# Will this change to a Trainium2 kernel pass its check?

The kernel runs 3 model parts in a row (whispd, granmoe, helium) on the 8 cores of one Trainium2 chip. It is written with Tile and Bass and kept as a source tree under src/, which a build step joins into one file. The check builds it, runs it in the instruction-level simulator with the race detector on, and compares the outputs with a reference. The source before the change passes.

## The change

~~~diff
--- a/src/common/stream.py
+++ b/src/common/stream.py
@@ -1,6 +1,6 @@
 RING = 8
 class Load:
-    def __init__(self, name, dst, src, after=(), ahead=5):
+    def __init__(self, name, dst, src, after=(), ahead=RING):
         self.name, self.dst, self.src, self.after, self.ahead = name, dst, src, after, ahead
 def slot(k, i):
     return k.sem(f"stream.{i % RING}")
--- a/src/granmoe/experts.py
+++ b/src/granmoe/experts.py
@@ -52,6 +52,7 @@
 def emit(k, index):
     order = tokens.ORDER
     products(k, 0, order, index)
+    fold.expert(k, 1, index)
     hidden(k, 0)
     for e in range(1, EXPERTS):
         products(k, e, order[:4], index)
--- a/src/granmoe/loads.py
+++ b/src/granmoe/loads.py
@@ -1,9 +1,12 @@
+from src.common.exchange import WITHIN
 from src.common.stream import Load
 from src.granmoe.config import BLOCKS, EXPERTS
+from src.whispd.handover import ARRIVED
 def vectors(k):
     gain = k.ins["granmoe_g_m"]
     rows = [(k.t.moe_gain_in[:, s : s + n], gain[f : f + 128 * n].rearrange("(p c) -> p c", c=n)) for s, f, n in BLOCKS]
     return rows + [(k.t.gates[:], k.ins["granmoe_gates"][:, :])]
+GATES = {"wu0.2": (("heads2", WITHIN), ("heads2.left", WITHIN)), "wu1.0": (("y0", ARRIVED),)}
 def block(slot):
     return slot // 2 * 2
 def weights(k):
@@ -16,6 +19,7 @@
                 out += [Load(f"{short}{e}.{s + c}", dst[:, s + c : s + c + 2, :], rows[:, c : c + 2, :]) for c in range(0, n, 2)]
         rows, dst = k.ins["granmoe_w_down"][e].rearrange("(p c) n -> p c n", c=4), getattr(k.t, f"wd{e}")
         out += [Load(f"wd{e}.{c}", dst[:, c, :], rows[:, c, :]) for c in range(4)]
-    first = next(i for i, load in enumerate(out) if load.name.startswith("wg1"))
-    return out[:first], out[first:]
+    for load in out:
+        load.after = GATES.get(load.name, ())
+    return out
 
--- a/src/schedule.py
+++ b/src/schedule.py
@@ -10,8 +10,7 @@
 from src.whispd import biases, cross_attn, cross_kv, cross_q, handover, loads, mlp, norms, out_proj, qkv, self_attn
 NORM = 18
 def emit(k):
-    early, late = granmoe_loads.weights(k)
-    every = loads.weights(k) + early + helium_loads.caches(k) + late + helium_loads.weights(k)
+    every = loads.weights(k) + granmoe_loads.weights(k) + helium_loads.caches(k) + helium_loads.weights(k)
     index = {load.name: i for i, load in enumerate(every)}
     enter(k, every)
     whispd(k, index)
@@ -107,7 +106,6 @@
     mlp.seed(k)
     warm.spin(k, 36, bank=3)
     granmoe_tokens.gain(k)
-    fold.expert(k, 0, index)
     consts.emit_folds(k)
     cache.rotation(k)
     out_proj.project(k, "heads2", index, "wco", t.mix_all2)
@@ -120,13 +118,11 @@
     tables.logs(k)
     mlp.down(k, index)
     handover.scatter(k)
-    fold.expert(k, 1, index)
+    fold.expert(k, 0, index)
     handover.emit(k)
 def granmoe(k, index):
     cache.zeros(k)
     exchange.blank_elsewhere(k, k.t.y0_rest, k.t.y1, k.t.y2)
-    for n in range(3):
-        cache.keys(k, n, index)
     granmoe_tokens.turned(k)
     granmoe_tokens.factor(k)
     tables.silu(k)
@@ -135,9 +131,11 @@
     combine.part(k)
 def helium(k, index):
     tables.logs(k)
-    warm.spin(k, 16, bank=3)
     combine.scatter_helium(k)
+    cache.keys(k, 0, index)
+    cache.keys(k, 1, index)
     combine.gather_helium(k)
+    cache.keys(k, 2, index)
     warm.spin(k, 16, bank=4)
     helium_tokens.emit(k)
     combine.scattered(k)
--- a/src/whispd/loads.py
+++ b/src/whispd/loads.py
@@ -1,4 +1,5 @@
-from src.common.stream import Load
+from src.common.exchange import WITHIN
+from src.common.stream import RING, Load
 from src.common.vectors import as_row, by_partition
 from src.whispd import config as c
 GAINS = {"g_a": c.GAIN_A, "b_a": c.BIAS_A, "g_c": c.GAIN_C, "b_c": c.BIAS_C, "g_m": c.GAIN_M, "b_m": c.BIAS_M}
@@ -19,14 +20,18 @@
     return [vector(k, v) for v in GROUPS[name]]
 def below_x(k):
     return [(k.t.x[96:97, i, :], as_row(k.ins["whispd_b_o"][:])) for i in range(2)]
-def _rows(k, dst, name, pieces=1):
+def _rows(k, dst, name, pieces=1, aheads=(), after=()):
     w, src, n = getattr(k.t, dst), k.ins["whispd_" + name].rearrange("(p c) n -> p c n", c=6), 6 // pieces
-    return [Load(f"{dst}.{i}", w[:, n * i : n * i + n, :], src[:, n * i : n * i + n, :], ahead=6 if pieces == 6 else 5) for i in range(pieces)]
+    out = [Load(f"{dst}.{i}", w[:, n * i : n * i + n, :], src[:, n * i : n * i + n, :]) for i in range(pieces)]
+    for load, ahead in zip(out, aheads):
+        load.ahead = ahead
+    out[0].after = after
+    return out
 def weights(k):
     mem = k.ins["whispd_mem"].rearrange("(p i) d -> p i d", p=128)
     mem = [Load(f"mem.{a}", k.t.mem[:, a:b, :], mem[:, a:b, :]) for a, b in ((0, 1), (1, 3), (3, 6))]
     down = k.ins["whispd_w_down"].rearrange("(m p) n -> p m n", p=128)
-    down = [Load(f"wdown.{m}", k.t.wdown[:, m, :], down[:, m, :], ahead=6) for m in range(6)]
+    down = [Load(f"wdown.{m}", k.t.wdown[:, m, :], down[:, m, :], ahead=3 if m < 3 else RING) for m in range(6)]
     return [
         Load("x", k.t.x[0:96], k.ins["whispd_x"].rearrange("(p r) d -> r p d", p=2)),
         mem[0],
@@ -38,9 +43,9 @@
         *_rows(k, "wv", "w_v"),
         mem[2],
         *_rows(k, "wo", "w_o", 6),
-        *_rows(k, "wcq", "w_cq"),
-        *_rows(k, "wco", "w_co", 6),
-        *_rows(k, "wup", "w_up", 6),
+        *_rows(k, "wcq", "w_cq", after=(("heads", WITHIN), ("heads.left", WITHIN))),
+        *_rows(k, "wco", "w_co", 6, (5,) * 6),
+        *_rows(k, "wup", "w_up", 6, (5, 5, 5, 5, 3, 3)),
         *down,
     ]
 
~~~

## Review

The change alters Load.ahead, adds after gates, moves fold.expert and cache.keys, and merges the early and late weight lists. How does src/common/stream.py place the loads, their slots, and their waits?

~~~text
$ cat -n src/common/stream.py | sed -n '1,80p'
1	RING = 8
2	class Load:
3	    def __init__(self, name, dst, src, after=(), ahead=5):
4	        self.name, self.dst, self.src, self.after, self.ahead = name, dst, src, after, ahead
5	def slot(k, i):
6	    return k.sem(f"stream.{i % RING}")
7	def complete(k, engine, i):
8	    engine.wait_ge(slot(k, i), 16 * (i // RING + 1))
9	def issue(k, loads, first=0, end=None):
10	    for i, load in list(enumerate(loads))[first:end]:
11	        for name, count in load.after:
12	            k.sp.wait_ge(k.sem(name), count)
13	        for before in sorted({i - load.ahead, i - RING}):
14	            if before >= 0:
15	                complete(k, k.sp, before)
16	        k.sp.dma_start(out=load.dst, in_=load.src).then_inc(slot(k, i), 16)
17	def need(k, engine, index, name):
18	    complete(k, engine, index[name])
~~~

src/common/stream.py lines 13 to 16 show that load i waits on SP for loads i-ahead and i-8. The change reorders calls in src/schedule.py. What is the emission order before the change?

~~~text
$ cat -n src/schedule.py | sed -n '1,80p'
1	from src.common import consts, exchange, stream, tables, vectors, warm
2	from src.common.order import wait
3	from src.granmoe import combine, experts, fold
4	from src.granmoe import loads as granmoe_loads
5	from src.granmoe import tokens as granmoe_tokens
6	from src.helium import attend, cache, output
7	from src.helium import loads as helium_loads
8	from src.helium import qkv as helium_qkv
9	from src.helium import tokens as helium_tokens
10	from src.whispd import biases, cross_attn, cross_kv, cross_q, handover, loads, mlp, norms, out_proj, qkv, self_attn
11	NORM = 18
12	def emit(k):
13	    early, late = granmoe_loads.weights(k)
14	    every = loads.weights(k) + early + helium_loads.caches(k) + late + helium_loads.weights(k)
15	    index = {load.name: i for i, load in enumerate(every)}
16	    enter(k, every)
17	    whispd(k, index)
18	    granmoe(k, index)
19	    helium(k, index)
20	    settle(k)
21	def enter(k, every):
22	    stream.issue(k, every, 0, 1)
23	    vectors.fetch(k, k.sp, "gain", loads.group(k, "gain"))
24	    stream.issue(k, every, 1)
25	    tables.logs(k)
26	    k.locate()
27	    vectors.fetch(k, k.pool, "keys", loads.group(k, "keys"))
28	    consts.emit(k)
29	    consts.below_keys(k, 0, 3)
30	    vectors.fetch(k, k.pool, "values", loads.group(k, "values"))
31	    vectors.fetch(k, k.pool, "out", loads.below_x(k))
32	    exchange.meet(k)
33	    for name in ("cross", "mlp"):
34	        vectors.fetch(k, k.pool, name, loads.group(k, name))
35	    vectors.fetch(k, k.pool, "granmoe", granmoe_loads.vectors(k))
36	    vectors.fetch(k, k.pool, "helium", helium_loads.vectors(k))
37	def whispd(k, index):
38	    self_attention(k, index)
39	    cross_attention(k, index)
40	    feed_forward(k, index)
41	def self_attention(k, index):
42	    t = k.t
43	    wait(k, k.pe, ("consts.pool", 1), ("consts.dve", 2))
44	    warm.spin(k, 30, bank=3)
45	    norms.statistics(k, index)
46	    norms.normalize(k)
47	    cross_kv.turned(k, 0, index)
48	    cross_kv.lifted(k, 0)
49	    norms.first_gains(k)
50	    qkv.seed(k)
51	    biases.keys(k)
52	    norms.turn_in(k)
53	    cross_kv.product_keys(k, 0, index)
54	    cross_kv.keys_copied(k, 0)
55	    consts.below_keys(k, 3, 8)
56	    cross_kv.product_values(k, 0, index)
57	    cross_kv.values_copied(k, 0)
58	    qkv.queries(k, index)
59	    qkv.keys(k, index)
60	    cross_kv.turned(k, 1, index)
61	    cross_kv.lifted(k, 1)
62	    self_attn.scores(k)
63	    self_attn.maxima(k)
64	    consts.below_keys(k, 8, 12)
65	    qkv.values(k, index)
66	    self_attn.rows(k)
67	    biases.values(k)
68	    self_attn.shift(k)
69	    self_attn.mix(k)
70	    cross_kv.product_keys(k, 1, index)
71	    self_attn.turned(k)
72	    cross_kv.keys_copied(k, 1)
73	    out_proj.gather(k, "heads", t.mix_t, t.mix_all, ("self.dve", 7))
74	    source_tiles(k, index)
75	    out_proj.project(k, "heads", index, "wo", t.mix_all)
76	def source_tiles(k, index):
77	    for i in range(1, 4):
78	        cross_kv.turned(k, i + 1, index)
79	        cross_kv.lifted(k, i + 1)
80	        if i > 1:
~~~

The second half of src/schedule.py holds the lines that the change moves. What stands between the old and the new places of fold.expert and cache.keys?

~~~text
$ cat -n src/schedule.py | sed -n '81,160p'
81	            cross_kv.product_keys(k, i, index)
82	            cross_kv.keys_copied(k, i)
83	        cross_kv.product_values(k, i, index)
84	        cross_kv.values_copied(k, i)
85	    cross_kv.turned(k, 5, index)
86	    cross_kv.lifted(k, 5)
87	    cross_kv.piece(k, 0)
88	    out_proj.seed_x(k, index)
89	    cross_q.seed(k)
90	    norms.other_gains(k)
91	def cross_attention(k, index):
92	    t = k.t
93	    cross_kv.product_keys(k, 4, index)
94	    cross_kv.product_values(k, 4, index)
95	    cross_kv.product_keys(k, 5, index)
96	    norms.before_cross(k)
97	    cross_kv.keys_copied(k, 4)
98	    cross_kv.keys_copied(k, 5)
99	    cross_kv.values_copied(k, 4)
100	    cross_kv.product_values(k, 5, index)
101	    cross_kv.values_copied(k, 5)
102	    cross_q.emit(k, index)
103	    cross_kv.piece(k, 1)
104	    cross_attn.emit(k, lambda: out_proj.seed_bias(k))
105	    cross_attn.finish(k)
106	    out_proj.gather(k, "heads2", t.mix_t2, t.mix_all2, ("cross.mix_t", 1))
107	    mlp.seed(k)
108	    warm.spin(k, 36, bank=3)
109	    granmoe_tokens.gain(k)
110	    fold.expert(k, 0, index)
111	    consts.emit_folds(k)
112	    cache.rotation(k)
113	    out_proj.project(k, "heads2", index, "wco", t.mix_all2)
114	def feed_forward(k, index):
115	    warm.spin(k, NORM, bank=3)
116	    norms.before_mlp(k)
117	    tables.gelu(k)
118	    mlp.up(k, index)
119	    mlp.quarter(k)
120	    tables.logs(k)
121	    mlp.down(k, index)
122	    handover.scatter(k)
123	    fold.expert(k, 1, index)
124	    handover.emit(k)
125	def granmoe(k, index):
126	    cache.zeros(k)
127	    exchange.blank_elsewhere(k, k.t.y0_rest, k.t.y1, k.t.y2)
128	    for n in range(3):
129	        cache.keys(k, n, index)
130	    granmoe_tokens.turned(k)
131	    granmoe_tokens.factor(k)
132	    tables.silu(k)
133	    granmoe_tokens.eighth(k)
134	    experts.emit(k, index)
135	    combine.part(k)
136	def helium(k, index):
137	    tables.logs(k)
138	    warm.spin(k, 16, bank=3)
139	    combine.scatter_helium(k)
140	    combine.gather_helium(k)
141	    warm.spin(k, 16, bank=4)
142	    helium_tokens.emit(k)
143	    combine.scattered(k)
144	    helium_qkv.project(k, index)
145	    helium_qkv.rotate(k)
146	    attend.scores(k)
147	    attend.soft(k)
148	    attend.turned(k)
149	    attend.mix(k, index)
150	    combine.output(k)
151	    output.residual(k)
152	    warm.spin(k, 12, bank=7)
153	    output.emit(k, index)
154	def settle(k):
155	    exchange.landed(k, k.pool, "meet")
156	    within = exchange.WITHIN
157	    sent = {"meet": 16, "heads": within, "kv.in0": 16, "kv.in1": 16, "heads2": within, "slices": within, "x2_in": 16, "x2": 16, "y1_in": 16, "mix_h": 16, "y1": 8}
158	    exchange.left(k, k.pool, *sent.items())
159	    exchange.left_by_some(k, "y0", 2 * within, handover.READERS)
160	    exchange.left_by_some(k, "y0_rest", 8, handover.OTHERS)
~~~

The fold.expert calls of experts 0 and 1 are moved. Which buffers and semaphores does a fold use on which engine?

~~~text
$ cat -n src/granmoe/fold.py | sed -n '1,40p'
1	from src.common.kinds import ADD, FN, MUL
2	from src.common.order import wait
3	from src.common.stream import need
4	from src.granmoe.loads import block
5	REPEAT = 6
6	def expert(k, e, index):
7	    t = k.t
8	    for m, w in enumerate(("wg", "wu")):
9	        rows = getattr(t, f"{w}{e}")
10	        need(k, k.act, index, f"{w}{e}.{block(REPEAT)}")
11	        need(k, k.dve, index, f"{w}{e}.{block(0)}")
12	        for c in (0, 1):
13	            n = 4 * e + 2 * m + c
14	            gain = lambda slot: t.moe_gain[:, slot : slot + 1]
15	            wait(k, k.act, ("moe.fd", max(n - 1, 0)), ("moe.gain", 1))
16	            k.act.activation(out=t.repeat[:, n % 2, :], in_=rows[:, REPEAT + c, :], func=FN.Copy, scale=gain(REPEAT + c)).then_inc(k.sem("moe.fa"), 1)
17	            wait(k, k.dve, ("moe.fa", n + 1), ("moe.gain", 1))
18	            k.dve.scalar_tensor_tensor(out=rows[:, c, :], in0=rows[:, c, :], scalar=gain(c), in1=t.repeat[:, n % 2, :], op0=MUL, op1=ADD).then_inc(k.sem("moe.fd"), 1)
~~~

The change adds fold.expert(k, 1, index) after the first products. What stands around it in src/granmoe/experts.py?

~~~text
$ cat -n src/granmoe/experts.py | sed -n '1,75p'
1	from src.common import exchange
2	from src.common.kinds import FN, MUL
3	from src.common.matmul import chain
4	from src.common.order import wait
5	from src.common.stream import need
6	from src.common.transpose import turn
7	from src.granmoe import fold, tokens
8	from src.granmoe.config import EXPERTS
9	from src.granmoe.loads import block
10	def products(k, e, slots, index):
11	    t, ring, order = k.t, e % 2, tokens.ORDER
12	    seen = {(w, block(slot)) for w in ("wg", "wu") for slot in order[: order.index(slots[0])]}
13	    for slot in slots:
14	        if e == 0:
15	            wait(k, k.pe, ("cache.copied", 1), ("cache.copied_dve", 2))
16	            tokens.ready(k, k.pe, slot)
17	        if slot == 0:
18	            wait(k, k.pe, ("moe.fd", 4 * e + 4))
19	        for w, bank, done, used in (("wg", 4, "moe.g", "moe.silu"), ("wu", 6, "moe.u", "moe.hid")):
20	            if slot == order[0] and e >= 2:
21	                wait(k, k.pe, (used, e - 1))
22	            if (w, block(slot)) not in seen:
23	                need(k, k.pe, index, f"{w}{e}.{block(slot)}")
24	                seen.add((w, block(slot)))
25	            last = k.pe.matmul(k.ps[bank + ring][:, :], lhsT=t.h_m[:, slot, :], rhs=getattr(t, f"{w}{e}")[:, slot, :], start=slot == order[0], stop=slot == order[-1], skip_group_check=True)
26	            if slot == order[-1]:
27	                last.then_inc(k.sem(done), 1)
28	def hidden(k, e):
29	    t, ring = k.t, e % 2
30	    wait(k, k.act, ("moe.g", e + 1), ("moe.hid", max(e - 1, 0)), ("moe.rs", 2))
31	    k.act.activation(out=t.silu[:, ring, :], in_=k.ps[4 + ring][:, :], func=FN.Silu, scale=t.moe_rstd[:, 0:1]).then_inc(k.sem("moe.silu"), 1)
32	    wait(k, k.dve, ("moe.u", e + 1), ("moe.silu", e + 1), ("moe.t", max(e - 1, 0)), ("moe.gated", 1))
33	    k.dve.scalar_tensor_tensor(out=t.hidden[:, ring, :], in0=k.ps[6 + ring][:, :], scalar=t.gated[:, e : e + 1], in1=t.silu[:, ring, :], op0=MUL, op1=MUL).then_inc(k.sem("moe.hid"), 1)
34	def turned(k, e):
35	    t, ring = k.t, e % 2
36	    wait(k, k.pe, ("moe.hid", e + 1), ("moe.hid_t", max(e - 1, 0)))
37	    turn(k.pe, [(k.pb[2 + ring][:, 128 * c : 128 * c + 128], t.hidden[:, ring, c:512:4]) for c in range(4)], t.ident).then_inc(k.sem("moe.t"), 1)
38	    wait(k, k.dve, ("moe.t", e + 1))
39	    if e == 0:
40	        exchange.left(k, k.dve, *((name, exchange.WITHIN) for name in ("slices", "heads", "heads2")))
41	    k.dve.tensor_copy(out=t.hidden_t[:, ring], in_=k.pb[2 + ring][:, 0:512].rearrange("f (c t) -> f c t", c=4)).then_inc(k.sem("moe.hid_t"), 1)
42	def down(k, e, index):
43	    t = k.t
44	    wait(k, k.pe, ("moe.hid_t", e + 1))
45	    for n in (0, 1):
46	        for c in range(4):
47	            if n == 0:
48	                need(k, k.pe, index, f"wd{e}.{c}")
49	            last = chain(k.pe, k.ps[n][:, :], [(t.hidden_t[:, e % 2, c, :], getattr(t, f"wd{e}")[:, c, 512 * n : 512 * n + 512])], opens=e == 0 and c == 0)
50	        if e == EXPERTS - 1:
51	            last.then_inc(k.sem("moe.y"), 1)
52	def emit(k, index):
53	    order = tokens.ORDER
54	    products(k, 0, order, index)
55	    hidden(k, 0)
56	    for e in range(1, EXPERTS):
57	        products(k, e, order[:4], index)
58	        turned(k, e - 1)
59	        if e < 3:
60	            fold.expert(k, e + 1, index)
61	        products(k, e, order[4:], index)
62	        hidden(k, e)
63	        down(k, e - 1, index)
64	    turned(k, EXPERTS - 1)
65	    down(k, EXPERTS - 1, index)
~~~

The change moves cache.keys behind the experts. What does src/helium/cache.py read, write and count?

~~~text
$ cat -n src/helium/cache.py | sed -n '1,70p'
1	from src.common.kinds import ADD, FREE, MUL
2	from src.common.order import wait
3	from src.common.stream import need
4	from src.common.transpose import turn
5	from src.helium.config import E
6	GROUP = 8
7	def zeros(k):
8	    wait(k, k.pool, ("mlp.down", 2))
9	    for i, (tensor, value) in enumerate(((k.t.q_sparse, 0.0), (k.t.ones_all, 1.0))):
10	        wait(k, k.pool, ("cache.zero", i))
11	        k.pool.memset(tensor[:], value).then_inc(k.sem("cache.zero"), 1)
12	def rotation(k):
13	    t, dve, d = k.t, k.dve, k.sem("rot.dve")
14	    even, odd = slice(0, 127, 2), slice(1, 128, 2)
15	    wait(k, dve, ("vec.helium", 80))
16	    dve.tensor_copy(out=t.hel_gain[:], in_=t.hel_gain_in[:]).then_inc(d, 1)
17	    dve.tensor_reduce(out=t.turn_by[:, 0:1], in_=t.ident[:, even], axis=FREE, op=ADD).then_inc(d, 1)
18	    dve.tensor_copy(out=t.turn_by[:, 3:4], in_=t.cos_in[:]).then_inc(d, 1)
19	    dve.wait_ge(d, 3)
20	    dve.tensor_scalar(out=t.turn_by[:, 1:2], in0=t.turn_by[:, 0:1], scalar1=2.0, scalar2=-1.0, op0=MUL, op1=ADD).then_inc(d, 1)
21	    dve.wait_ge(d, 4)
22	    dve.tensor_tensor(out=t.turn_by[:, 2:3], in0=t.turn_by[:, 1:2], in1=t.sin_in[:], op=MUL).then_inc(d, 1)
23	    dve.tensor_scalar(out=t.turned_cos[:], in0=t.ident[:], scalar1=t.turn_by[:, 3:4], scalar2=None, op0=MUL).then_inc(d, 1)
24	    dve.wait_ge(d, 6)
25	    for out, src in ((even, odd), (odd, even)):
26	        dve.scalar_tensor_tensor(out=t.turn_all[:, out], in0=t.ident[:, src], scalar=t.turn_by[:, 2:3], in1=t.turned_cos[:, out], op0=MUL, op1=ADD).then_inc(d, 1)
27	def keys(k, n, index):
28	    t, bank = k.t, k.pb[5 + n]
29	    need(k, k.pe, index, f"k_cache.{n}")
30	    turn(k.pe, [(bank[:, E * i : E * i + E], t.k_cache[:, GROUP * n + i, :]) for i in range(GROUP)], t.ident).then_inc(k.sem("cache.turned"), 1)
31	    engine = k.act if n == 1 else k.dve
32	    wait(k, engine, ("cache.turned", n + 1), ("mlp.down", 2))
33	    copy = engine.copy if n == 1 else engine.tensor_copy
34	    copy(out=t.keys_t[:, GROUP * n : GROUP * n + GROUP, 0:E], in_=bank[:, :].rearrange("e (b s) -> e b s", b=GROUP)).then_inc(k.sem("cache.copied" if n == 1 else "cache.copied_dve"), 1)
~~~

src/granmoe/experts.py line 15 makes PE wait for cache.copied 1 and cache.copied_dve 2 in products of expert 0, while the change emits cache.keys behind the experts. Who else touches these semaphores, or cache.turned?

~~~text
$ grep -rnE 'cache\.(copied|turned|zero|keys)|moe\.(fd|fa)|keys_t|kv\.pv' src
src/schedule.py:126:    cache.zeros(k)
src/schedule.py:129:        cache.keys(k, n, index)
src/whispd/cross_kv.py:22:    wait(k, k.act, ("kv.turned", i + 1), ("kv.pv", max(i - 1, 0)))
src/whispd/cross_kv.py:38:    chain(k.pe, k.ps[VALUES[i]][:, 0:192], [(mem_t[:, c, :], t.wcv[:, c, :]) for c in range(6)], opens=True).then_inc(k.sem("kv.pv"), 1)
src/whispd/cross_kv.py:43:    wait(k, k.act, ("kv.pv", i + 1))
src/granmoe/experts.py:15:            wait(k, k.pe, ("cache.copied", 1), ("cache.copied_dve", 2))
src/granmoe/experts.py:18:            wait(k, k.pe, ("moe.fd", 4 * e + 4))
src/granmoe/fold.py:15:            wait(k, k.act, ("moe.fd", max(n - 1, 0)), ("moe.gain", 1))
src/granmoe/fold.py:16:            k.act.activation(out=t.repeat[:, n % 2, :], in_=rows[:, REPEAT + c, :], func=FN.Copy, scale=gain(REPEAT + c)).then_inc(k.sem("moe.fa"), 1)
src/granmoe/fold.py:17:            wait(k, k.dve, ("moe.fa", n + 1), ("moe.gain", 1))
src/granmoe/fold.py:18:            k.dve.scalar_tensor_tensor(out=rows[:, c, :], in0=rows[:, c, :], scalar=gain(c), in1=t.repeat[:, n % 2, :], op0=MUL, op1=ADD).then_inc(k.sem("moe.fd"), 1)
src/helium/tokens.py:22:    wait(k, k.pe, ("hel.act", 1), ("cache.zero", 2))
src/helium/plan.py:12:    ("keys_t", [128, 24, 130], BF16),
src/helium/cache.py:10:        wait(k, k.pool, ("cache.zero", i))
src/helium/cache.py:11:        k.pool.memset(tensor[:], value).then_inc(k.sem("cache.zero"), 1)
src/helium/cache.py:30:    turn(k.pe, [(bank[:, E * i : E * i + E], t.k_cache[:, GROUP * n + i, :]) for i in range(GROUP)], t.ident).then_inc(k.sem("cache.turned"), 1)
src/helium/cache.py:32:    wait(k, engine, ("cache.turned", n + 1), ("mlp.down", 2))
src/helium/cache.py:34:    copy(out=t.keys_t[:, GROUP * n : GROUP * n + GROUP, 0:E], in_=bank[:, :].rearrange("e (b s) -> e b s", b=GROUP)).then_inc(k.sem("cache.copied" if n == 1 else "cache.copied_dve"), 1)
src/helium/loads.py:2:READ_OUT = (("kv.pv", 6),)
src/helium/attend.py:12:    chain(k.pe, out, [(t.q_sparse[:, PAIRS * b : PAIRS * b + PAIRS], t.keys_t[:, b, 0:KEYS]) for b in range(B)], opens=True).then_inc(k.sem("hel.pe"), 1)
src/helium/qkv.py:38:    wait(k, pe, ("hel.dve", 3), ("rot.dve", 8), ("cache.copied_dve", 2), ("cache.copied", 1))
src/helium/qkv.py:41:    wait(k, k.dve, ("hel.pe", 5), ("cache.zero", 1))
src/helium/qkv.py:45:    k.act.copy(out=t.keys_t[:, :, E], in_=k.ps[7][:, 0:B]).then_inc(k.sem("hel.act"), 1)
~~~

The wait at experts.py line 15 goes through wait of src/common/order.py. Does that function emit a blocking wait on the named engine for every pair?

~~~text
$ cat -n src/common/order.py | sed -n '1,40p'
1	def wait(k, engine, *conditions):
2	    for name, count in conditions:
3	        engine.wait_ge(k.sem(name), count)
~~~

The order of the PE queue decides whether the wait blocks its own supplier. How does src/main.py build the kernel around emit?

~~~text
$ cat -n src/main.py | sed -n '1,80p'
1	from src import schedule
2	from src.common import arena
3	from src.common import plan as shared
4	from src.common.context import Context
5	from src.granmoe import config as granmoe
6	from src.granmoe import plan as granmoe_plan
7	from src.helium import config as helium
8	from src.helium import plan as helium_plan
9	from src.whispd import config as whispd
10	from src.whispd import plan as whispd_plan
11	def input_shard_spec():
12	    return {**whispd.SPEC, **granmoe.SPEC, **helium.SPEC}
13	def tile_stack_whispd_granmoe_helium_kernel(tc, ins, outs):
14	    nc = tc.nc
15	    slab, banks = arena.slab(nc)
16	    with slab, banks as psum:
17	        k = Context(tc, ins, psum, shared.PLACES + whispd_plan.PLACES + granmoe_plan.PLACES + helium_plan.PLACES)
18	        with tc.tile_critical(name="stack", no_gpsimd_drain=True):
19	            schedule.emit(k)
20	        y0, y1, y2 = outs
21	        nc.sync.dma_start(out=y2[:, :], in_=k.t.y2[:].rearrange("b r c -> b (r c)"))
22	        nc.scalar.dma_start(out=y0[0:128, :], in_=k.t.y0[:])
23	        nc.sync.dma_start(out=y1[:, :], in_=k.t.y1[:])
24	        nc.scalar.dma_start(out=y0[128:192, :], in_=k.t.y0_rest[:])
~~~

src/common/order.py lines 2 and 3 emit a plain wait_ge per pair, the grep shows cache.py line 34 as the sole incrementer of both cache.copied semaphores, and main.py runs schedule.emit in one critical section. Do the engine handles of Context keep or alter program order and waits?

~~~text
$ grep -rnE . src/common/context.py
1:from types import SimpleNamespace
2:from src.common import arena
3:class Context:
4:    def __init__(self, tc, ins, psum, placings):
5:        nc = self.nc = tc.nc
6:        self.tc, self.ins = tc, ins
7:        self.pe, self.act, self.dve, self.pool, self.sp = nc.tensor, nc.scalar, nc.vector, nc.gpsimd, nc.sync
8:        self.t = arena.place(nc, placings)
9:        self.ps, self.pb = arena.banks(psum)
10:        self._sems = {}
11:    def sem(self, name):
12:        if name not in self._sems:
13:            self._sems[name] = self.tc.alloc_semaphore(name, fresh=True)
14:        return self._sems[name]
15:    def locate(self):
16:        pe = self.pe.partition_id()
17:        self.at = SimpleNamespace(
18:            pe_rows=self.pe.snap(pe // 4 * 96),
19:            pe_half=self.pe.snap(pe // 4 * 768),
20:            pe_mask=self.pe.snap(96 - pe // 4 * 96),
21:            pe_column=self.pe.snap(pe % 4 * 256),
22:        )
~~~

Context takes the engines straight from nc, with fresh semaphores, so its lines change no wait or order. The PSUM banks of cache.keys are 5, 6 and 7 by cache.py line 28. What does src/granmoe/combine.py ask of PE between the experts and the moved keys, and does anything there supply cache.copied?

~~~text
$ cat -n src/granmoe/combine.py | sed -n '1,60p'
1	from src.common import exchange
2	from src.common.kinds import ADD, MUL
3	from src.common.matmul import chain
4	from src.common.order import wait
5	from src.granmoe.config import FACTOR
6	def part(k):
7	    t = k.t
8	    for n in (0, 1):
9	        wait(k, k.dve, ("moe.y", n + 1), ("moe.eighth", 2))
10	        cols = slice(512 * n, 512 * n + 512)
11	        k.dve.scalar_tensor_tensor(out=t.part_m[:, cols], in0=k.ps[n][:, :], scalar=FACTOR, in1=t.eighth[:, cols], op0=MUL, op1=ADD).then_inc(k.sem("moe.part"), 1)
12	def scatter_helium(k):
13	    wait(k, k.pool, ("moe.part", 2))
14	    exchange.scatter(k, "x2_in", k.t.x2_in[:], k.t.part_m[1:49:2, :], "R (S i) c -> S (R i) c")
15	def gather_helium(k):
16	    t = k.t
17	    exchange.landed(k, k.pe, "x2_in")
18	    wait(k, k.pe, ("moe.part", 2))
19	    for n in (0, 1):
20	        chain(k.pe, k.ps[n][0:3, :], [(t.fold3[:], t.x2_in[:, 512 * n : 512 * n + 512])], opens=True).then_inc(k.sem("x2.pe"), 1)
21	    wait(k, k.act, ("x2.pe", 1))
22	    k.act.copy(out=t.x2_own[:, 0:512], in_=k.ps[0][0:3, :]).then_inc(k.sem("x2.act"), 1)
23	    wait(k, k.dve, ("x2.pe", 2))
24	    k.dve.tensor_copy(out=t.x2_own[:, 512:1024], in_=k.ps[1][0:3, :]).then_inc(k.sem("x2.dve"), 1)
25	    wait(k, k.pool, ("x2.act", 1), ("x2.dve", 1))
26	    exchange.gather(k, "x2", t.x2[:], t.x2_own[:], "R i c -> S (R i) c")
27	def scattered(k):
28	    exchange.landed(k, k.pool, "x2")
29	    exchange.scatter(k, "y1_in", k.t.y1_in[:], k.t.part_m[:], "R (S i) c -> S (R i) c")
30	def output(k):
31	    t = k.t
32	    exchange.landed(k, k.pe, "y1_in")
33	    wait(k, k.pe, ("x2.act", 1), ("x2.dve", 1))
34	    for n in (0, 1):
35	        chain(k.pe, k.ps[n][0:16, :], [(t.fold16[:], t.y1_in[:, 512 * n : 512 * n + 512])], opens=True).then_inc(k.sem("y1.pe"), 1)
36	    for n in (0, 1):
37	        wait(k, k.act, ("y1.pe", n + 1))
38	        k.act.copy(out=t.y1_own[:, 512 * n : 512 * n + 512], in_=k.ps[n][0:16, :]).then_inc(k.sem("y1.act"), 1)
39	    wait(k, k.pool, ("y1.act", 2))
40	    exchange.to_root(k, "y1", lambda rank: (t.y1[16 * rank : 16 * rank + 16], t.y1_own[:]))
~~~

combine.py supplies no cache.copied. That Tile keeps the written order per engine inside the section is likely, not read. Does the check end in a deadlock at the wait of experts.py line 15?

## Verdict

1. The change moves the three cache.keys calls from before experts.emit to helium, merges the granmoe loads, gates some loads and moves the folds of experts 0 and 1.
2. PE, deciding: experts.py line 15, untouched, makes PE wait for cache.copied 1 and cache.copied_dve 2 before the first product of expert 0. The grep over src shows cache.py line 34 as the only place that increments them. Those copies on ACT and DVE wait for cache.turned n+1 (line 32), which the PE transposes of line 30 increment.
3. Before, these transposes stood ahead of the products on PE. Now they follow experts.emit. PE stands at line 15, the transposes stay behind it, and no copy can run. Context adds no reordering; that the critical section keeps the written order is likely.
4. Later links stop too: moe.y never comes, so combine.part and the x2_in scatter wait as well.
5. Stream slots: stream.py line 13 keeps the wait for load i-8, so increments on one slot stay ordered.
6. Fold: expert 0 before the products supplies moe.fd 4 in unchanged n order, and expert 1 follows, so this count closes.
7. Open: the SP gates on heads.left, heads2.left and y0 were not followed through their routes. They weigh less than step 3.

Forecast: deadlock.

## The check

~~~text
tile_stack_whispd_granmoe_helium.py: 46 modules, 1630 lines
E   concourse.bass_interp.DeadlockException: Deadlock detected!
Core 4 deadlocked waiting for Sem204 (cache.copied), sem=0 is_ge 1 in I-21203
Core 4 deadlocked waiting for Sem213 (moe.part), sem=0 is_ge 2 in I-21513
Core 4 deadlocked waiting for Sem206 (moe.g), sem=0 is_ge 1 in I-21267
Core 4 deadlocked waiting for Sem207 (moe.u), sem=0 is_ge 1 in I-21271
Core 4 deadlocked waiting for Sem118 (x2), sem=0 is_ge 16 in I-444
(cores stuck: [0, 1, 2, 3, 4, 5, 6, 7]; every core's waits and its program are in check.log)
1 failed
~~~

## Finding the cause

The check ended in a deadlock on cache.copied with sem 0 on core 4, with all 8 cores listed as stuck, as line 15 of experts.py brings about. Dropping the wait uncovers PSUM order: who uses banks 4 to 7 before the experts and after them?

~~~text
$ grep -rnE 'k\.p[sb]\[|[A-Z]+ = .*\(?[4-7]|bank' src
src/main.py:15:    slab, banks = arena.slab(nc)
src/main.py:16:    with slab, banks as psum:
src/schedule.py:43:    warm.spin(k, 30, bank=3)
src/schedule.py:107:    warm.spin(k, 36, bank=3)
src/schedule.py:113:    warm.spin(k, NORM, bank=3)
src/schedule.py:139:    warm.spin(k, 16, bank=4)
src/schedule.py:150:    warm.spin(k, 12, bank=7)
src/common/warm.py:1:def spin(k, count, bank=7):
src/common/warm.py:3:        k.pe.matmul(k.ps[bank][:, 0:128], lhsT=k.t.ident[:], rhs=k.t.ident[:], start=True, stop=True, skip_group_check=True)
src/common/arena.py:5:FIRST, END = 16512, 229344
src/common/arena.py:26:def banks(psum):
src/common/arena.py:34:        nc.psum_tensor("banks", [128, 8 * 512], F32),
src/common/exchange.py:2:LANDED = 16
src/common/exchange.py:4:WITHIN = 4 * EACH
src/common/context.py:9:        self.ps, self.pb = arena.banks(psum)
src/common/prenorm.py:4:EPS = 1e-5
src/common/prenorm.py:27:def normalize_banks(k, name, tile):
src/common/prenorm.py:35:def transposed(k, name, m, gain, bias, bank, out, ready_at):
src/common/prenorm.py:40:            dst = k.pb[bank + part]
src/common/prenorm.py:46:        src = k.pb[bank][:, c * rows : (c + 1) * rows]
src/common/prenorm.py:50:        src = k.pb[bank + 1][:, (c - 3) * rows : (c - 2) * rows]
src/common/prenorm.py:52:def residual(k, name, tile, gain, bias, bank, out):
src/common/prenorm.py:54:    normalize_banks(k, name, tile)
src/common/prenorm.py:55:    transposed(k, name, 1, gain, bias, bank, out, [[(name + ".dve", 5), (name + ".act", 3)]])
src/common/prenorm.py:56:ORDER = (0, 3, 1, 4, 2, 5)
src/whispd/cross_attn.py:12:SHIFTED = (5, 7)
src/whispd/cross_attn.py:15:    bank = k.ps[2 + n % RING]
src/whispd/cross_attn.py:22:    chain(k.pe, bank[0:ROWS, :].rearrange("q (i r) -> q i r", i=4), [(t.queries_c[:, h, :], t.keys_c[:, 4 * j : 4 * j + 4, h, :])], opens=True).then_inc(k.sem("cross.s"), 1)
src/whispd/cross_attn.py:25:    softmax.negated_max(k.dve, t.neg9[:, at : at + 1], bank[0:ROWS, :]).then_inc(k.sem("cross.max"), 1)
src/whispd/cross_attn.py:32:    src = k.ps[4][E : E + 1, h * 96 : h * 96 + 96]
src/whispd/cross_attn.py:36:    k.act.copy(out=k.t.queries_c[E : E + 1, h, :], in_=k.ps[4][E : E + 1, h * 96 : h * 96 + 96]).then_inc(k.sem("cross.row"), 1)
src/whispd/cross_attn.py:39:    bank = k.ps[SHIFTED[u % 2]]
src/whispd/cross_attn.py:43:        last = k.pe.matmul(bank[:, i * 96 : i * 96 + 96], lhsT=t.keys_c[:, 4 * j + i, h, :], rhs=t.queries_c[:, h, :], start=i == 0, stop=True, skip_group_check=True)
src/whispd/cross_attn.py:47:    softmax.weights(k.act, out, bank[:, 0:384].rearrange("r (i q) -> r i q", i=4), SCALE).then_inc(k.sem("cross.exp"), 1)
src/whispd/cross_attn.py:53:        last = chain(k.pe, k.ps[6][0:ROWS, h * WIDE : h * WIDE + WIDE], [(t.probs_c[:, h, i, :], values(t, i)[:, h, :])], opens=h == 0 and i == 0)
src/whispd/cross_attn.py:62:            warm.spin(k, 4, bank=6)
src/whispd/cross_attn.py:85:    mixed = k.ps[6][0:ROWS, 0 : HEADS * WIDE].rearrange("q (h e) -> q h e", h=HEADS)
src/whispd/cross_attn.py:88:    turn(k.pe, [(k.pb[2][0:32, j * 96 : j * 96 + 96], t.mixed[:, j:192:6]) for j in range(6)], t.ident).then_inc(k.sem("cross.turned"), 1)
src/whispd/cross_attn.py:90:    k.dve.tensor_copy(out=t.mix_t2[:], in_=k.pb[2][0:32, 0:576]).then_inc(k.sem("cross.mix_t"), 1)
src/whispd/cross_q.py:9:    for i, (out, cols) in enumerate(pair_and_third(k.ps[4], 96)):
(172 lines in all)
~~~

The mlp stands before the handover. Which engine reads its banks last?

~~~text
$ cat -n src/whispd/mlp.py | sed -n '1,60p'
1	from src.common import exchange
2	from src.common.kinds import ADD, FN
3	from src.common.matmul import chain, row
4	from src.common.order import wait
5	from src.common.prenorm import ORDER, ready
6	from src.common.stream import need
7	from src.whispd.config import B_DOWN, B_UP, ROWS
8	from src.whispd.out_proj import HALVES
9	def seed(k):
10	    t = k.t
11	    for m in range(6):
12	        row(k.pe, _hidden(k, m), t.rows[0:1, B_UP + 128 * m : B_UP + 128 * m + 128], t.ones[0:1, 0:96], opens=m % 3 == 0)
13	    for bank, lo, hi in HALVES:
14	        row(k.pe, k.ps[6 + bank][0:ROWS, 0 : hi - lo], t.quarter[0:1, 0:96], t.rows[0:1, B_DOWN + lo : B_DOWN + hi], opens=True)
15	def _hidden(k, m):
16	    return k.ps[4 + m // 3][:, m % 3 * 96 : m % 3 * 96 + 96]
17	def up(k, index):
18	    t = k.t
19	    for i in range(6):
20	        need(k, k.pe, index, f"wup.{i}")
21	    for m in range(6):
22	        for c in ORDER:
23	            if m == 0:
24	                ready(k, k.pe, "ln_m", c)
25	            last = chain(k.pe, _hidden(k, m), [(t.wup[:, c, 128 * m : 128 * m + 128], t.h_t[:, c, 0:96])])
26	        if m % 3 == 2:
27	            last.then_inc(k.sem("mlp.up"), 1)
28	    exchange.left(k, k.act, *((f"kv.in{n}", 2 * exchange.EACH) for n in (0, 1)))
29	    for i in range(2):
30	        wait(k, k.act, ("mlp.up", i + 1))
31	        k.act.activation(out=t.hid_t[:, 3 * i : 3 * i + 3, :], in_=k.ps[4 + i][:, 0:288].rearrange("f (m q) -> f m q", m=3), func=FN.Gelu_apprx_tanh).then_inc(k.sem("mlp.act"), 1)
32	def quarter(k):
33	    wait(k, k.act, ("ln_m.dve", 5), ("ln_m.act", 3))
34	    for bank, lo, hi in HALVES:
35	        k.act.mul(k.t.quarter_x[:, lo:hi], k.ps[bank][0:ROWS, 0 : hi - lo], 0.25).then_inc(k.sem("mlp.quarter"), 1)
36	def down(k, index):
37	    t = k.t
38	    for i in range(6):
39	        need(k, k.pe, index, f"wdown.{i}")
40	    for bank, lo, hi in HALVES:
41	        for m in range(6):
42	            wait(k, k.pe, ("mlp.act", m // 3 + 1))
43	            last = chain(k.pe, k.ps[6 + bank][0:ROWS, 0 : hi - lo], [(t.hid_t[:, m, :], t.wdown[:, m, lo:hi])])
44	        last.then_inc(k.sem("mlp.down"), 1)
45	    for bank, lo, hi in HALVES:
46	        wait(k, k.dve, ("mlp.down", bank + 1), ("mlp.quarter", bank + 1))
47	        k.dve.tensor_tensor(out=t.part[:, lo:hi], in0=k.ps[6 + bank][0:ROWS, 0 : hi - lo], in1=t.quarter_x[:, lo:hi], op=ADD).then_inc(k.sem("mlp.part"), 1)
~~~

The moved keys stand in helium before helium_tokens.emit, two of them before combine.gather_helium and one after it. Which banks does that code write, and could it overtake the copies of cache.py line 34?

~~~text
$ cat -n src/helium/tokens.py | sed -n '1,50p'
1	from src.common import exchange
2	from src.common.kinds import FN, MUL
3	from src.common.matmul import chain
4	from src.common.order import wait
5	from src.common.transpose import turn
6	from src.helium.config import B, CHUNKS, EPS
7	def emit(k):
8	    t = k.t
9	    exchange.landed(k, k.pe, "x2")
10	    turn(k.pe, [(k.pb[2][:, B * c : B * c + B], t.x2[:, c:1024:CHUNKS]) for c in range(CHUNKS)], t.ident).then_inc(k.sem("hel.pe"), 1)
11	    wait(k, k.dve, ("hel.pe", 1))
12	    x = k.pb[2][:, 0 : CHUNKS * B].rearrange("p (c b) -> p c b", c=CHUNKS)
13	    wait(k, k.dve, ("rot.dve", 1))
14	    for h in range(2):
15	        some = slice(CHUNKS * h, CHUNKS * h + CHUNKS)
16	        gain = t.hel_gain[:, some].rearrange("p (c o) -> p c o", o=1).broadcast_to([128, CHUNKS, B])
17	        k.dve.tensor_tensor(out=t.h_h[:, some, :], in0=x, in1=gain, op=MUL).then_inc(k.sem("hel.dve"), 1)
18	    wait(k, k.act, ("hel.dve", 2))
19	    k.act.activation(out=t.squares[:], in_=k.pb[2][:, 0 : CHUNKS * B], func=FN.Square).then_inc(k.sem("hel.act"), 1)
20	def factor(k):
21	    t = k.t
22	    wait(k, k.pe, ("hel.act", 1), ("cache.zero", 2))
23	    out = k.ps[3][:, 0:B]
24	    chain(k.pe, out, [(t.ones_all[:], t.squares[:, B * c : B * c + B]) for c in range(CHUNKS)], opens=True).then_inc(k.sem("hel.pe"), 1)
25	    wait(k, k.act, ("hel.pe", 2))
26	    k.act.activation(out=t.hel_rstd[:], in_=out, func=FN.Ln, scale=1.0 / (128 * CHUNKS), bias=EPS).then_inc(k.sem("hel.act"), 1)
27	    wait(k, k.act, ("hel.act", 2))
28	    k.act.activation(out=t.hel_rstd[:], in_=t.hel_rstd[:], func=FN.Exp, scale=-0.5).then_inc(k.sem("hel.act"), 1)
~~~

The grep showed a wait for cache.copied_dve 2 and cache.copied 1 at src/helium/qkv.py line 38. Does PE write banks 5 to 7 before that wait?

~~~text
$ cat -n src/helium/qkv.py | sed -n '1,60p'
1	from src.common.kinds import FN, MUL
2	from src.common.matmul import chain
3	from src.common.order import wait
4	from src.common.stream import need
5	from src.helium import tokens
6	from src.helium.config import B, CHUNKS, E, G, SCALE, STEP
7	def _slots(k, first, products):
8	    last = None
9	    for s in range(first, first + CHUNKS):
10	        for n, (out, w, at) in enumerate(products):
11	            last = k.pe.matmul(out, lhsT=w[:, s, at : at + E], rhs=k.t.h_h[:, s, :], start=s == 0 and n == 0, stop=s == 2 * CHUNKS - 1, skip_group_check=True)
12	    return last
13	def project(k, index):
14	    t, pe, ps = k.t, k.pe, k.ps
15	    heads = [(ps[4][:, 0:B], t.wq_h, 0), (ps[4][:, B : 2 * B], t.wq_h, E), (ps[4][:, 2 * B : 3 * B], t.wk_h, 0)]
16	    for name in (*(f"wq_h.{i}" for i in range(4)), "wk_h.0", "wk_h.1"):
17	        need(k, pe, index, name)
18	    wait(k, pe, ("hel.dve", 1))
19	    _slots(k, 0, heads)
20	    tokens.factor(k)
21	    wait(k, pe, ("hel.dve", 2))
22	    _slots(k, CHUNKS, heads).then_inc(k.sem("hel.pe"), 1)
23	    for i in range(2):
24	        need(k, pe, index, f"wv_h.{i}")
25	    for first in (0, CHUNKS):
26	        last = _slots(k, first, [(ps[5][:, 0:B], t.wv_h, 0)])
27	    last.then_inc(k.sem("hel.pe"), 1)
28	    wait(k, k.dve, ("hel.pe", 3), ("hel.act", 3))
29	    wide = t.hel_rstd[:].rearrange("p (o b) -> p o b", o=1).broadcast_to([128, G + 1, B])
30	    three = lambda ap: ap.rearrange("p (n b) -> p n b", b=B)
31	    k.dve.tensor_tensor(out=three(t.qk_t[:]), in0=three(ps[4][:, 0 : 3 * B]), in1=wide, op=MUL).then_inc(k.sem("hel.dve"), 1)
32	    wait(k, k.dve, ("hel.pe", 4))
33	    k.dve.tensor_tensor(out=t.v_t[:], in0=ps[5][:, 0:B], in1=t.hel_rstd[:], op=MUL).then_inc(k.sem("hel.dve"), 1)
34	def sparse(tensor):
35	    return tensor[:].rearrange("p (b x) -> p b x", x=STEP)[:, :, 0:33:32]
36	def rotate(k):
37	    t, pe = k.t, k.pe
38	    wait(k, pe, ("hel.dve", 3), ("rot.dve", 8), ("cache.copied_dve", 2), ("cache.copied", 1))
39	    chain(pe, k.ps[6][:, 0 : G * B], [(t.turn_all[:], t.qk_t[:, 0 : G * B])], opens=True).then_inc(k.sem("hel.pe"), 1)
40	    chain(pe, k.ps[7][:, 0:B], [(t.turn_all[:], t.qk_t[:, G * B : 3 * B])], opens=True).then_inc(k.sem("hel.pe"), 1)
41	    wait(k, k.dve, ("hel.pe", 5), ("cache.zero", 1))
42	    queries = k.ps[6][:, 0 : G * B].rearrange("e (g b) -> e b g", g=G)
43	    k.dve.tensor_scalar(out=sparse(t.q_sparse), in0=queries, scalar1=SCALE, scalar2=None, op0=MUL).then_inc(k.sem("hel.dve"), 1)
44	    wait(k, k.act, ("hel.pe", 6))
45	    k.act.copy(out=t.keys_t[:, :, E], in_=k.ps[7][:, 0:B]).then_inc(k.sem("hel.act"), 1)
~~~

PE banks 5 to 7 are free at the moved keys: turned of expert 3 waits for moe.hid 4. After them, qkv.py line 26 writes bank 5 behind hel.dve, and line 38 awaits the copies. Does the kernel pass once the stale wait is gone?

The message names cache.copied with sem 0 where 1 is awaited. That is line 15 of src/granmoe/experts.py, on PE before the first product of expert 0. The change in src/schedule.py moved cache.keys from granmoe to helium, so the PE transposes of cache.py line 30 stand behind this wait, and the copies of line 34 need them. The stuck moe.g, moe.u and moe.part waits follow from it. The wait guarded banks 5 to 7 against products overwriting uncopied transposes; with the keys after the experts it guards nothing. For banks 6 and 7 of the mlp, the last reads are the DVE reads of mlp.py line 47; banks 4 and 5 are covered by mlp.act 2.

~~~diff
--- a/src/granmoe/experts.py
+++ b/src/granmoe/experts.py
@@ -12,7 +12,6 @@
     seen = {(w, block(slot)) for w in ("wg", "wu") for slot in order[: order.index(slots[0])]}
     for slot in slots:
         if e == 0:
-            wait(k, k.pe, ("cache.copied", 1), ("cache.copied_dve", 2))
             tokens.ready(k, k.pe, slot)
         if slot == 0:
             wait(k, k.pe, ("moe.fd", 4 * e + 4))
~~~

The deadlock on cache.copied should go away and the kernel likely passes. The remaining risk is a bank or stream order in the moved keys or a new SP gate whose other side was not read to the end, which would show as a race or another wait.

~~~text
tile_stack_whispd_granmoe_helium.py: 46 modules, 1629 lines
Relative error of output 0 in the simulator: 4.685e-03
Relative error of output 1 in the simulator: 5.063e-03
Relative error of output 2 in the simulator: 6.052e-03
1 passed
~~~

## Why

The change to src/schedule.py emits the three cache.keys calls after experts.emit, while line 15 of src/granmoe/experts.py still makes PE wait for cache.copied 1 and cache.copied_dve 2 before the first product of expert 0. Both semaphores are incremented at line 34 of src/helium/cache.py, by copies that wait for the PE transposes of line 30, and those transposes now follow the wait on PE. The run stopped with cache.copied at 0 on core 4 and listed all eight cores as stuck. With line 15 as the one line removed, the check passed. In these runs, PE got through where the transposes behind cache.copied came before every PE wait on it, as in the source before the change and the passing version, and hung where one such wait came first.

Read before the verdict: src/common/stream.py:1-80, src/schedule.py:1-80, src/schedule.py:81-160, src/granmoe/fold.py:1-40, src/granmoe/experts.py:1-75, src/helium/cache.py:1-70, src/common/order.py:1-40, src/main.py:1-80, src/granmoe/combine.py:1-60.
